# Will this change to a Trainium2 kernel pass its check?

The kernel runs 3 model parts in a row (unet, mamba780, pythia1b) on the 8 cores of one Trainium2 chip. It is written with Tile and Bass and kept as a source tree under src/, which a build step joins into one file. The check builds it, runs it in the instruction-level simulator with the race detector on, and compares the outputs with a reference. The source before the change passes.

## The change

~~~diff
--- a/src/mamba/rows.py
+++ b/src/mamba/rows.py
@@ -3,7 +3,7 @@
 from src.common.roots import by_pool
 from src.mamba.config import CH, EPS, INNER, ROWS
 BLOCKS = (2, 1, 0)
-WHO = "ddaaaaaaa"
+WHO = "daaaaaaaa"
 def residual(k):
     s, p = k.sb, k.pool
     p.wait_ge(k.sem("un.y"), 4)
--- a/src/mamba/ssd.py
+++ b/src/mamba/ssd.py
@@ -1,8 +1,8 @@
 from src.common.kernel import ALU, BF
 from src.mamba.config import HEAD, HEADS, MINE
-INSIDE, CARRIED_PE, CARRIED_DV = {2: 5, 1: 8, 0: 9}, {2: 6, 1: 10}, {2: 11, 1: 13}
-FIRST_DV = {2: 6, 1: 8, 0: 10}
-STATE_DV, STATE_PE, COPIED_DV = {2: 5, 1: 7}, {2: 4, 1: 7}, {2: 9, 1: 12}
+INSIDE, CARRIED_PE, CARRIED_DV = {2: 5, 1: 9, 0: 10}, {2: 6, 1: 8}, {2: 6, 1: 9}
+FIRST_DV = {2: 4, 1: 11, 0: 13}
+STATE_DV, STATE_PE, COPIED_DV = {2: 3, 1: 7}, {2: 4, 1: 7}, {2: 5, 1: 8}
 def heads(ap):
     return ap.rearrange("p (h e) -> p h e", h=HEADS)
 def over(col, c, n):
@@ -18,9 +18,10 @@
     a.copy(s["link"][:], bank[:, 0:384]).then_inc(k.sem("ms.ac"), 1)
     v.wait_ge(k.sem("ms.ac"), 1)
     v.wait_ge(k.sem("mf.ac"), 18)
-    for c in (2, 1, 0):
-        e = s["E"][:, 6 * c : 6 * c + 6]
-        v.tensor_tensor(e, e, s["link"][:, 128 * c : 128 * c + 128].unsqueeze(1).to_broadcast([128, HEADS, 128]), ALU.mult).then_inc(k.sem("ms.dv"), 1)
+    linked(k, 2)
+def linked(k, c):
+    e = k.sb["E"][:, 6 * c : 6 * c + 6]
+    k.dve.tensor_tensor(e, e, k.sb["link"][:, 128 * c : 128 * c + 128].unsqueeze(1).to_broadcast([128, HEADS, 128]), ALU.mult).then_inc(k.sem("ms.dv"), 1)
 def turn(k):
     s, pe, sp = k.sb, k.pe, k.sem("ms.pe")
     b4, b5, eye = k.ps[4][:].bitcast(BF), k.ps[5][:].bitcast(BF), s["eye_bf"]
@@ -47,11 +48,11 @@
     v.tensor_tensor(heads(s["vald2"][:, 1]), turned(k, 1), over(s["f2"], 1, HEAD), ALU.mult).then_inc(dv, 1)
     v.wait_ge(k.sem("ms.ac"), 2)
     v.tensor_tensor(heads(s["vald"][:, 2]), turned(k, 2), over(s["dt"], 2, HEAD), ALU.mult).then_inc(dv, 1)
+def values1(k):
+    k.dve.tensor_tensor(heads(k.sb["vald2"][:, 0]), turned(k, 0), over(k.sb["f2"], 0, HEAD), ALU.mult).then_inc(k.sem("ms.dv"), 1)
 def late_values(k, c):
-    s, v, dv = k.sb, k.dve, k.sem("ms.dv")
-    if c == 1:
-        v.tensor_tensor(heads(s["vald2"][:, 0]), turned(k, 0), over(s["f2"], 0, HEAD), ALU.mult).then_inc(dv, 1)
-    v.tensor_tensor(heads(s["vald"][:, c]), turned(k, c), over(s["dt"], c, HEAD), ALU.mult).then_inc(dv, 1)
+    linked(k, c)
+    k.dve.tensor_tensor(heads(k.sb["vald"][:, c]), turned(k, c), over(k.sb["dt"], c, HEAD), ALU.mult).then_inc(k.sem("ms.dv"), 1)
 def state(k, n, bank):
     s, pe = k.sb, k.pe
     pe.wait_ge(k.sem("ms.dv"), STATE_DV[n])
--- a/src/schedule.py
+++ b/src/schedule.py
@@ -100,49 +100,46 @@
     for x in (1, 2, 3):
         m_conv.taps(k, x)
         m_conv.activate(k, x)
+    proj.gate(k, b[6], 2, "mf.ac", 12)
     k.pe.wait_ge(k.sem("mf.ac"), 16)
     ssd.link(k, b[7])
+    gate.silu(k, 2, b[6])
     ssd.turn(k)
     ssd.values(k)
-    proj.gate(k, b[6], 2, "mf.ac", 12)
-    gate.silu(k, 2, b[6])
-    ssd.late_values(k, 1)
     ssd.state(k, 2, b[0])
     ssd.state_copy(k, 2, b[0])
     ssd.inside(k, 2, b[1])
-    ssd.late_values(k, 0)
     ssd.carried_pe(k, 2, b[2])
     ssd.carried_dve(k, 2, b[2])
-    ssd.state(k, 1, b[3])
-    ssd.inside(k, 1, b[5])
-    ssd.inside(k, 0, b[4])
     gate.gate(k, 2, b[1])
-    ssd.state_copy(k, 1, b[3])
-    rows.spread(k, 0, b[2], (k.sem("ms.dv"), 11))
+    ssd.values1(k)
     gate.turn(k, 2, b[6])
     m_output.partial24(k, b[7])
+    ssd.state(k, 1, b[3])
+    ssd.state_copy(k, 1, b[3])
+    k.pe.wait_ge(k.sem("mg.dv"), 1)
+    m_output.residual_rows(k, b[1], b[2])
     ssd.carried_pe(k, 1, b[0])
-    k.pe.wait_ge(k.sem("mg.dv"), 1)
-    k.pe.wait_ge(k.sem("mr.rx"), 1)
-    m_output.residual_rows(k, b[1], b[2])
-    proj.gate(k, b[3], 1, "ms.dv", 12)
+    ssd.carried_dve(k, 1, b[0])
+    ssd.late_values(k, 1)
+    proj.gate(k, b[3], 1, "ms.dv", 8)
     gate.silu(k, 1, b[3])
-    ssd.carried_dve(k, 1, b[0])
+    ssd.inside(k, 1, b[5])
+    ssd.late_values(k, 0)
     gate.gate(k, 1, b[5])
     m_output.residual_turn(k, b[2])
     proj.gate(k, b[6], 0, "mg.t", 2)
     gate.silu(k, 0, b[6])
+    ssd.inside(k, 0, b[4])
     gate.turn(k, 1, b[3])
     gate.gate(k, 0, b[4])
-    rows.spread(k, 1, b[7], (k.sem("mo.p24"), 1))
-    rows.spread(k, 2, b[1], (k.sem("mo.x"), 3))
-    rows.partial_pe(k, 0, b[0], (k.sem("ms.dv"), 13))
+    rows.partial_pe(k, 0, b[0], (k.sem("ms.dv"), 9))
     rows.copy(k, 0, b[0])
     gate.turn(k, 0, b[6])
+    rows.spread(k, 0, b[7], (k.sem("mo.p24"), 1))
+    rows.spread(k, 1, b[1], (k.sem("mo.x"), 3))
     load_table(k, SQRT)
     rows.squares_send(k)
-    rows.partial_pe(k, 1, b[7], (k.sem("mr.rx"), 2))
-    rows.copy(k, 1, b[7])
     p_prep.gains(k)
 def pythia_layer(k, y1):
     b = k.ps
@@ -151,13 +148,15 @@
     stream.issue(k, pythia.L_PO, pythia.out(k) + pythia.down(k, 0) + pythia.down(k, 1))
     k.pe.wait_ge(k.sem("mg.t"), 4)
     m_output.sum24(k, b[6])
+    rows.partial_pe(k, 1, b[7], (k.sem("mr.rx"), 1))
+    rows.copy(k, 1, b[7])
     rows.partial_pe(k, 2, b[2], (k.sem("mo.x"), 4))
     rows.copy(k, 2, b[2])
     rows.partial_pe(k, 3, b[5], (k.sem("mg.dv"), 2))
     rows.copy(k, 3, b[5])
     rows.partial_send(k, 0)
     p_norm.mean(k, b[6][:, 312:336])
-    rows.partial_pe(k, 4, b[1], (k.sem("mr.rx"), 3))
+    rows.partial_pe(k, 4, b[1], (k.sem("mr.rx"), 2))
     rows.copy(k, 4, b[1])
     rows.squares_scale(k)
     p_norm.variance(k, b[6][:, 336:360])
@@ -182,6 +181,7 @@
     p_qkv.finish(k, b[4][:, 0:96], b[6][:, 0:48], b[0])
     p_attention.scores(k, b[3], b[1])
     p_attention.softmax(k, b[1])
+    rows.spread(k, 2, b[5], rows.copied(k, 3))
     ffn.up(k, b[0], range(0, 4))
     k.pe.wait_ge(k.sem("pq.dv"), 3)
     p_attention.turn(k, b[3], b[4])
~~~

## Review

Nothing has been printed yet beyond the diff, which renumbers the ms.dv and ms.pe thresholds in src/mamba/ssd.py and reorders the calls in src/schedule.py. src/mamba/ssd.py is read here in its state before the change. Which instruction increments ms.dv, ms.pe and ms.ac, in which order, and which waits do inside, carried_pe, carried_dve, state and state_copy hold?

~~~text
$ cat -n src/mamba/ssd.py | sed -n '1,80p'
1	from src.common.kernel import ALU, BF
2	from src.mamba.config import HEAD, HEADS, MINE
3	INSIDE, CARRIED_PE, CARRIED_DV = {2: 5, 1: 8, 0: 9}, {2: 6, 1: 10}, {2: 11, 1: 13}
4	FIRST_DV = {2: 6, 1: 8, 0: 10}
5	STATE_DV, STATE_PE, COPIED_DV = {2: 5, 1: 7}, {2: 4, 1: 7}, {2: 9, 1: 12}
6	def heads(ap):
7	    return ap.rearrange("p (h e) -> p h e", h=HEADS)
8	def over(col, c, n):
9	    return col[:, HEADS * c : HEADS * c + HEADS].unsqueeze(2).to_broadcast([128, HEADS, n])
10	def link(k, bank):
11	    s, pe, a, v = k.sb, k.pe, k.act, k.dve
12	    pe.wait_ge(k.sem("mq.in"), 32)
13	    for c in range(3):
14	        t = slice(128 * c, 128 * c + 128)
15	        mm = pe.matmul(bank[:, t], s["putT"][:, t], s["getT"][:, t])
16	    mm.then_inc(k.sem("ms.pe"), 1)
17	    a.wait_ge(k.sem("ms.pe"), 1)
18	    a.copy(s["link"][:], bank[:, 0:384]).then_inc(k.sem("ms.ac"), 1)
19	    v.wait_ge(k.sem("ms.ac"), 1)
20	    v.wait_ge(k.sem("mf.ac"), 18)
21	    for c in (2, 1, 0):
22	        e = s["E"][:, 6 * c : 6 * c + 6]
23	        v.tensor_tensor(e, e, s["link"][:, 128 * c : 128 * c + 128].unsqueeze(1).to_broadcast([128, HEADS, 128]), ALU.mult).then_inc(k.sem("ms.dv"), 1)
24	def turn(k):
25	    s, pe, sp = k.sb, k.pe, k.sem("ms.pe")
26	    b4, b5, eye = k.ps[4][:].bitcast(BF), k.ps[5][:].bitcast(BF), s["eye_bf"]
27	    pe.wait_ge(k.sem("mc.ac"), 7)
28	    pe.wait_ge(k.sem("mq.in"), 32)
29	    for c in range(3):
30	        for m in range(3):
31	            dst = (b4[:, 512 * c : 512 * c + 384] if c < 2 else b5[:, 0:384])[:, 128 * m : 128 * m + 128]
32	            mm = pe.transpose(dst, s["valT"][:, m, 128 * c : 128 * c + 128], eye[:])
33	        if c == 1:
34	            mm.then_inc(sp, 1)
35	    for c in range(2):
36	        mm = pe.transpose(b5[:, 512 + 128 * c : 640 + 128 * c], s["putT"][:, 128 * c : 128 * c + 128], eye[:])
37	    mm.then_inc(sp, 1)
38	def turned(k, c):
39	    b4, b5 = k.ps[4][:].bitcast(BF), k.ps[5][:].bitcast(BF)
40	    return heads(b4[:, 512 * c : 512 * c + 384] if c < 2 else b5[:, 0:384])
41	def values(k):
42	    s, v, a, sp, dv = k.sb, k.dve, k.act, k.sem("ms.pe"), k.sem("ms.dv")
43	    a.wait_ge(sp, 3)
44	    a.copy(s["put2"][:].rearrange("p c n -> p (c n)"), k.ps[5][:].bitcast(BF)[:, 512:768]).then_inc(k.sem("ms.ac"), 1)
45	    v.wait_ge(sp, 2)
46	    v.tensor_tensor(heads(s["vald3"][:]), turned(k, 0), over(s["f3"], 0, HEAD), ALU.mult).then_inc(dv, 1)
47	    v.tensor_tensor(heads(s["vald2"][:, 1]), turned(k, 1), over(s["f2"], 1, HEAD), ALU.mult).then_inc(dv, 1)
48	    v.wait_ge(k.sem("ms.ac"), 2)
49	    v.tensor_tensor(heads(s["vald"][:, 2]), turned(k, 2), over(s["dt"], 2, HEAD), ALU.mult).then_inc(dv, 1)
50	def late_values(k, c):
51	    s, v, dv = k.sb, k.dve, k.sem("ms.dv")
52	    if c == 1:
53	        v.tensor_tensor(heads(s["vald2"][:, 0]), turned(k, 0), over(s["f2"], 0, HEAD), ALU.mult).then_inc(dv, 1)
54	    v.tensor_tensor(heads(s["vald"][:, c]), turned(k, c), over(s["dt"], c, HEAD), ALU.mult).then_inc(dv, 1)
55	def state(k, n, bank):
56	    s, pe = k.sb, k.pe
57	    pe.wait_ge(k.sem("ms.dv"), STATE_DV[n])
58	    pe.wait_ge(k.sem("ms.ac"), 2)
59	    terms = ((0, s["vald3"][:]), (1, s["vald2"][:, 1])) if n == 2 else ((0, s["vald2"][:, 0]),)
60	    for c, val in terms:
61	        mm = pe.matmul(bank[:, 0:MINE], s["put2"][:, c], val, start=(c == 0), stop=(c == n - 1))
62	    mm.then_inc(k.sem("ms.pe"), 1)
63	def state_copy(k, n, bank):
64	    k.dve.wait_ge(k.sem("ms.pe"), STATE_PE[n])
65	    k.dve.tensor_copy(k.sb[f"S{n}"][:], bank[:, 0:MINE]).then_inc(k.sem("ms.dv"), 1)
66	def inside(k, c, bank):
67	    s, pe = k.sb, k.pe
68	    pe.wait_ge(k.sem("ms.dv"), FIRST_DV[c])
69	    for m in range(3):
70	        pe.matmul(bank[:, 128 * m : 128 * m + 128], s["valT"][:, m, 128 * c : 128 * c + 128], s["dskip"][:, m], start=(m == 0), stop=False, skip_group_check=True)
71	    for h in range(HEADS):
72	        mm = pe.matmul(bank[:, HEAD * h : HEAD * h + HEAD], s["E"][:, 6 * c + h], s["vald"][:, c, HEAD * h : HEAD * h + HEAD],
73	                       start=False, stop=(h == HEADS - 1), skip_group_check=True)
74	    mm.then_inc(k.sem("ms.pe"), 1)
75	def carried_pe(k, c, bank):
76	    k.pe.wait_ge(k.sem("ms.dv"), COPIED_DV[c])
77	    k.pe.matmul(bank[:, 0:MINE], k.sb["getT"][:, 128 * c : 128 * c + 128], k.sb[f"S{c}"][:]).then_inc(k.sem("ms.pe"), 1)
78	def carried_dve(k, c, bank):
79	    k.dve.wait_ge(k.sem("ms.pe"), CARRIED_PE[c])
80	    k.dve.tensor_tensor(heads(k.sb["ysum"][:, c - 1]), heads(bank[:, 0:MINE]), over(k.sb["er"], c, HEAD), ALU.mult).then_inc(k.sem("ms.dv"), 1)
~~~

The lines gave the order: under the new calls ms.dv runs 1 E of chunk 2, 2 vald3, 3 vald2[1], 4 vald[2], 5 S2, 6 ysum[1], then values1 7, S1 8, ysum[0] 9, chunk 1 10 and 11, chunk 0 12 and 13. How does src/schedule.py, named by the diff, place all of these calls and what surrounds them?

~~~text
$ cat -n src/schedule.py | sed -n '72,151p'
72	        proj.dt(k, b[0])
73	        proj.group(k, b[1])
74	        norm.sums(k, b[7])
75	    proj.first(k, b[3], aside)
76	    decay.steps(k, b[0])
77	    norm.spread(k, b[6])
78	    m_conv.pad(k)
79	    m_conv.scale(k, 0)
80	    proj.channels(k, b[4], 128)
81	    decay.cumulate(k, b[0])
82	    m_conv.share(k, b[2])
83	    m_conv.share_send(k, b[2])
84	    decay.fades(k, 0, b[7], "mn.dv", 1)
85	    decay.fades(k, 1, b[0], "md.dv", 8)
86	    decay.fades(k, 2, b[6], "mn.dv", 2)
87	    for x in (1, 2):
88	        m_conv.scale(k, x)
89	    decay.fades(k, 3, b[7], "mf.ac", 4)
90	    decay.fades(k, 4, b[0], "mf.ac", 8)
91	    decay.factors(k)
92	    load_table(k, SILU)
93	    k.pe.wait_ge(k.sem("un.y"), 4)
94	    proj.channels(k, b[5], 256)
95	    m_conv.scale(k, 3)
96	    rows.residual(k)
97	    output.send_rows(k, y0)
98	    stream.issue_by(k.pool, k.sem("w.qkv"), pythia.attention(k, "kv"))
99	    rows.repeat(k)
100	    for x in (1, 2, 3):
101	        m_conv.taps(k, x)
102	        m_conv.activate(k, x)
103	    k.pe.wait_ge(k.sem("mf.ac"), 16)
104	    ssd.link(k, b[7])
105	    ssd.turn(k)
106	    ssd.values(k)
107	    proj.gate(k, b[6], 2, "mf.ac", 12)
108	    gate.silu(k, 2, b[6])
109	    ssd.late_values(k, 1)
110	    ssd.state(k, 2, b[0])
111	    ssd.state_copy(k, 2, b[0])
112	    ssd.inside(k, 2, b[1])
113	    ssd.late_values(k, 0)
114	    ssd.carried_pe(k, 2, b[2])
115	    ssd.carried_dve(k, 2, b[2])
116	    ssd.state(k, 1, b[3])
117	    ssd.inside(k, 1, b[5])
118	    ssd.inside(k, 0, b[4])
119	    gate.gate(k, 2, b[1])
120	    ssd.state_copy(k, 1, b[3])
121	    rows.spread(k, 0, b[2], (k.sem("ms.dv"), 11))
122	    gate.turn(k, 2, b[6])
123	    m_output.partial24(k, b[7])
124	    ssd.carried_pe(k, 1, b[0])
125	    k.pe.wait_ge(k.sem("mg.dv"), 1)
126	    k.pe.wait_ge(k.sem("mr.rx"), 1)
127	    m_output.residual_rows(k, b[1], b[2])
128	    proj.gate(k, b[3], 1, "ms.dv", 12)
129	    gate.silu(k, 1, b[3])
130	    ssd.carried_dve(k, 1, b[0])
131	    gate.gate(k, 1, b[5])
132	    m_output.residual_turn(k, b[2])
133	    proj.gate(k, b[6], 0, "mg.t", 2)
134	    gate.silu(k, 0, b[6])
135	    gate.turn(k, 1, b[3])
136	    gate.gate(k, 0, b[4])
137	    rows.spread(k, 1, b[7], (k.sem("mo.p24"), 1))
138	    rows.spread(k, 2, b[1], (k.sem("mo.x"), 3))
139	    rows.partial_pe(k, 0, b[0], (k.sem("ms.dv"), 13))
140	    rows.copy(k, 0, b[0])
141	    gate.turn(k, 0, b[6])
142	    load_table(k, SQRT)
143	    rows.squares_send(k)
144	    rows.partial_pe(k, 1, b[7], (k.sem("mr.rx"), 2))
145	    rows.copy(k, 1, b[7])
146	    p_prep.gains(k)
147	def pythia_layer(k, y1):
148	    b = k.ps
149	    k.sp.wait_ge(k.sem("mj.pe"), 10)
150	    k.sp.wait_ge(k.sem("mg.r24"), 64)
151	    stream.issue(k, pythia.L_PO, pythia.out(k) + pythia.down(k, 0) + pythia.down(k, 1))
~~~

The ms.dv order of src/mamba/ssd.py also needs its outside readers, and the diff changes WHO in src/mamba/rows.py and moves the spread calls in src/schedule.py. Which semaphores, engines and tiles do spread, partial_pe, copy, copied and squares_send of src/mamba/rows.py use, and what does WHO select?

~~~text
$ cat -n src/mamba/rows.py | sed -n '1,80p'
1	from src.common.exchange import GAIN, deal, on_rank0_wait, to_rank0
2	from src.common.kernel import ALU, AXIS
3	from src.common.roots import by_pool
4	from src.mamba.config import CH, EPS, INNER, ROWS
5	BLOCKS = (2, 1, 0)
6	WHO = "ddaaaaaaa"
7	def residual(k):
8	    s, p = k.sb, k.pool
9	    p.wait_ge(k.sem("un.y"), 4)
10	    deal(k, s["rx"][:, :, 0:1280], s["xt"][:, 0:3], "R (S a) i c -> S a i (R c)", k.sem("mr.x"), k.sem("mg.l"))
11	def repeat(k):
12	    k.pool.wait_ge(k.sem("mr.x"), 16)
13	    k.pool.tensor_copy(k.sb["rx"][:, :, 1280:CH], k.sb["rx"][:, :, 0:256]).then_inc(k.sem("mr.dup"), 1)
14	def spread(k, j, bank, *waits):
15	    s, i = k.sb, BLOCKS[j]
16	    for wait in ((k.sem("mr.dup"), 1), *waits):
17	        k.pe.wait_ge(*wait)
18	    for n in range(3):
19	        mm = k.pe.matmul(bank[32 * n : 32 * n + 32, :], s["eye_bf"][0:ROWS, 0:32], s["rx"][:, i, 512 * n : 512 * n + 512], tile_position=(0, 32 * n))
20	    mm.then_inc(k.sem("mr.sp"), 1)
21	    k.act.wait_ge(k.sem("mr.sp"), j + 1)
22	    k.act.copy(s["rxs"][:, i], bank[0:96, :]).then_inc(k.sem("mr.rx"), 1)
23	def squares_begin(k):
24	    k.pool.memset(k.sb["ssr"][:], 1.0)
25	def squares_send(k):
26	    k.pool.wait_ge(k.sem("mg.sq"), 3)
27	    for n in range(3):
28	        deal(k, k.sb["ssr"][32 * n : 32 * n + ROWS], k.sb["ssq"][:], "R (S a) i -> S a R i", k.sem("mr.s"), k.sem("mg.l"))
29	def squares_scale(k):
30	    v, dv, rs = k.dve, k.sem("mr.dv"), k.sb["rs"][:]
31	    v.wait_ge(k.sem("mr.s"), 48)
32	    v.tensor_reduce(rs, k.sb["ssr"][:].rearrange("p r i -> p i r"), AXIS.X, ALU.add).then_inc(dv, 1)
33	    v.wait_ge(dv, 1)
34	    v.tensor_scalar(rs, rs, 1.0 / INNER, EPS, ALU.mult, ALU.add).then_inc(dv, 1)
35	    k.pool.wait_ge(dv, 2)
36	    by_pool(k, rs).then_inc(k.sem("mr.pool"), 1)
37	def copied(k, x):
38	    return k.sem(f"mr.e{WHO[x]}"), WHO[: x + 1].count(WHO[x])
39	def partial_pe(k, x, bank, *waits):
40	    s, pe, i, n = k.sb, k.pe, BLOCKS[x // 3], x % 3
41	    for wait in ((k.sem("mg.t"), 2 + x // 3), *waits):
42	        pe.wait_ge(*wait)
43	    for m in range(3):
44	        mm = pe.matmul(bank[:], s["gT"][:, m, 128 * i : 128 * i + 128], s["wor"][:, m, 512 * n : 512 * n + 512], start=(m == 0), stop=(m == 2))
45	    mm.then_inc(k.sem("mr.pe"), 1)
46	def copy(k, x, bank):
47	    j, n = x // 3, x % 3
48	    eng = {"a": k.act, "d": k.dve}[WHO[x]]
49	    dst = (k.sb["pb"][:, j] if j < 2 else k.sb["pb2"][:])[:, 512 * n : 512 * n + 512]
50	    eng.wait_ge(k.sem("mr.pe"), x + 1)
51	    (eng.copy if WHO[x] == "a" else eng.tensor_copy)(dst, bank[:]).then_inc(copied(k, x)[0], 1)
52	def partial_send(k, j):
53	    k.pool.wait_ge(k.sem("mr.s"), 48)
54	    for x in range(3 * j, 3 * j + 3):
55	        k.pool.wait_ge(*copied(k, x))
56	    src = k.sb["pb"][:, j] if j < 2 else k.sb["pb2"][:]
57	    deal(k, k.sb["rb"][:, BLOCKS[j]], src, "R (S a) c -> S (R a) c", k.sem(f"mr.r{j}"), k.sem("mr.l"))
58	def finish(k, j, bank, *waits):
59	    s, pe, v, i = k.sb, k.pe, k.dve, BLOCKS[j]
60	    for wait in ((k.sem(f"mr.r{j}"), 16), *waits):
61	        pe.wait_ge(*wait)
62	    for n in range(3):
63	        mm = pe.matmul(bank[32 * n : 32 * n + 32, :], s["pick"][:, 0:32], s["rb"][:, i, 512 * n : 512 * n + 512], tile_position=(0, 32 * n))
64	    mm.then_inc(k.sem("mr.fin"), 1)
65	    for wait in ((k.sem("mr.fin"), j + 1), (k.sem("mr.pool"), 1), (k.sem("mr.rx"), 3)):
66	        v.wait_ge(*wait)
67	    v.scalar_tensor_tensor(s["yb"][0:96, i], bank[0:96, :], s["rs"][:, i : i + 1], s["rxs"][:, i], ALU.mult, ALU.add).then_inc(k.sem("mr.y"), 1)
68	def send(k, dram, j):
69	    out = dram.rearrange("(s a) c -> s a c", s=8)
70	    def moves(r):
71	        return [(out[r, :, 512 * n : 512 * n + 512], k.sb["yb"][32 * n : 32 * n + ROWS, BLOCKS[j]]) for n in range(3)]
72	    k.pool.wait_ge(k.sem("mr.y"), j + 1)
73	    k.act.wait_ge(k.sem("mr.y"), j + 1)
74	    for dst, src in moves(0):
75	        k.act.dma_start(out=dst, in_=src).then_inc(k.sem(f"mo.own{j}"), 16)
76	    to_rank0(k, moves, f"mo.rows{j}")
77	def stored(k, j):
78	    k.pool.wait_ge(k.sem(f"mo.own{j}"), 48)
79	    on_rank0_wait(k, f"mo.rows{j}", GAIN, f"y1.{j}")
~~~

src/mamba/rows.py showed that spread reads rx and eye_bf on PE and writes rxs on ACT, and that finish waits mr.rx 3. The diff moves spread of block 0 beyond pythia softmax, onto bank 5 after copied(k, 3). What does pythia_layer in src/schedule.py put before and after it on PE, ACT and bank 5?

~~~text
$ cat -n src/schedule.py | sed -n '147,226p'
147	def pythia_layer(k, y1):
148	    b = k.ps
149	    k.sp.wait_ge(k.sem("mj.pe"), 10)
150	    k.sp.wait_ge(k.sem("mg.r24"), 64)
151	    stream.issue(k, pythia.L_PO, pythia.out(k) + pythia.down(k, 0) + pythia.down(k, 1))
152	    k.pe.wait_ge(k.sem("mg.t"), 4)
153	    m_output.sum24(k, b[6])
154	    rows.partial_pe(k, 2, b[2], (k.sem("mo.x"), 4))
155	    rows.copy(k, 2, b[2])
156	    rows.partial_pe(k, 3, b[5], (k.sem("mg.dv"), 2))
157	    rows.copy(k, 3, b[5])
158	    rows.partial_send(k, 0)
159	    p_norm.mean(k, b[6][:, 312:336])
160	    rows.partial_pe(k, 4, b[1], (k.sem("mr.rx"), 3))
161	    rows.copy(k, 4, b[1])
162	    rows.squares_scale(k)
163	    p_norm.variance(k, b[6][:, 336:360])
164	    load_table(k, EXP)
165	    rows.partial_pe(k, 5, b[3], (k.sem("mg.t"), 3))
166	    rows.copy(k, 5, b[3])
167	    rows.partial_send(k, 1)
168	    rows.partial_pe(k, 6, b[7], rows.copied(k, 1))
169	    rows.copy(k, 6, b[7])
170	    rows.partial_pe(k, 7, b[0], rows.copied(k, 0))
171	    rows.copy(k, 7, b[0])
172	    p_norm.affine(k, 0, "ha")
173	    p_norm.affine(k, 1, "hm")
174	    p_output.begin(k)
175	    for i, out in enumerate((b[4][:, 0:48], b[4][:, 48:96], b[6][:, 0:48])):
176	        p_qkv.project(k, i, out)
177	    rows.partial_pe(k, 8, b[2], rows.copied(k, 2))
178	    rows.copy(k, 8, b[2])
179	    rows.partial_send(k, 2)
180	    on_rank0_wait(k, "un.rows", GAIN, "y0.ok")
181	    k.pe.wait_ge(*rows.copied(k, 7))
182	    p_qkv.finish(k, b[4][:, 0:96], b[6][:, 0:48], b[0])
183	    p_attention.scores(k, b[3], b[1])
184	    p_attention.softmax(k, b[1])
185	    ffn.up(k, b[0], range(0, 4))
186	    k.pe.wait_ge(k.sem("pq.dv"), 3)
187	    p_attention.turn(k, b[3], b[4])
188	    p_attention.mix(k, b[6])
189	    ffn.up(k, b[0], range(4, 8))
190	    load_table(k, GELU)
191	    ffn.gelu(k, b[0])
192	    for j, bank in ((0, b[2]), (1, b[7])):
193	        rows.finish(k, j, bank, rows.copied(k, 8))
194	        rows.send(k, y1[j], j)
195	    p_output.partial(k, b[1])
196	    p_output.send(k, b[1])
197	def last_rows(k, y1):
198	    b = k.ps
199	    rows.finish(k, 2, b[5])
200	    rows.send(k, y1[2], 2)
201	    p_output.reduce_dve(k)
202	    rows.stored(k, 0)
203	    rows.stored(k, 1)
204	    p_output.rows(k, b[0])
205	    rows.stored(k, 2)
206	    k.pool.wait_ge(k.sem("po.y"), 16)
207	    for n in (3, 4):
208	        k.pool.wait_ge(*sent(k, n))
209	    k.pool.wait_ge(k.sem("mg.l"), 16 * 12)
210	    k.pool.wait_ge(k.sem("mr.l"), 16 * 3)
211	    sends_done(k, 4)
212	def store(k, out, dram):
213	    with k.tc.If(k.rank(k.sp) == 0):
214	        k.nc.sync.dma_start(out=out, in_=dram)
215	def run(k):
216	    arena.place(k, unet.PLAN)
217	    arena.place(k, mamba.PLAN)
218	    arena.place(k, pythia.PLAN)
219	    arena.banks(k)
220	    y0 = k.nc.dram_tensor("y0_rows", [512, 1280], BF)
221	    y1 = [k.nc.dram_tensor(f"y1_rows{j}", [128, 1536], BF) for j in range(3)]
222	    with arena.section(k, "unet"):
223	        unet_layer(k)
224	    with arena.section(k, "mamba", [("y0.ok", [y0]), *((f"y1.{j}", [y1[j]]) for j in range(3))]):
225	        mamba_stream(k, y0)
226	        mamba_layer(k, y0)
~~~

src/mamba/rows.py showed rx written by residual and repeat and read by spread; its lifetime after the diff is open. Where in src/ do rx, rxs, vald, vald2, vald3, link, ysum, E and the mr.rx or ms.dv counts appear, including placement?

~~~text
$ grep -rnE '"(rx|rxs|vald|vald2|vald3|link|ysum|E|S1|wor|mr\.rx|ms\.dv|ms\.pe|mr\.ed|mr\.ea)"' src
src/mamba/output.py:33:            mm = pe.matmul(bank[32 * n : 32 * n + 32, :], s["gT24"][:, m], s["wor"][:, m, 512 * n : 512 * n + 512], start=(m == 0), stop=(m == 2),
src/mamba/decay.py:64:        a.activation(s["E"][:, q], bank[:, 128 * i : 128 * i + 128], ACT.Exp, bias=s["nrl"][:, q : q + 1]).then_inc(fa, 1)
src/mamba/rows.py:10:    deal(k, s["rx"][:, :, 0:1280], s["xt"][:, 0:3], "R (S a) i c -> S a i (R c)", k.sem("mr.x"), k.sem("mg.l"))
src/mamba/rows.py:13:    k.pool.tensor_copy(k.sb["rx"][:, :, 1280:CH], k.sb["rx"][:, :, 0:256]).then_inc(k.sem("mr.dup"), 1)
src/mamba/rows.py:19:        mm = k.pe.matmul(bank[32 * n : 32 * n + 32, :], s["eye_bf"][0:ROWS, 0:32], s["rx"][:, i, 512 * n : 512 * n + 512], tile_position=(0, 32 * n))
src/mamba/rows.py:22:    k.act.copy(s["rxs"][:, i], bank[0:96, :]).then_inc(k.sem("mr.rx"), 1)
src/mamba/rows.py:44:        mm = pe.matmul(bank[:], s["gT"][:, m, 128 * i : 128 * i + 128], s["wor"][:, m, 512 * n : 512 * n + 512], start=(m == 0), stop=(m == 2))
src/mamba/rows.py:65:    for wait in ((k.sem("mr.fin"), j + 1), (k.sem("mr.pool"), 1), (k.sem("mr.rx"), 3)):
src/mamba/rows.py:67:    v.scalar_tensor_tensor(s["yb"][0:96, i], bank[0:96, :], s["rs"][:, i : i + 1], s["rxs"][:, i], ALU.mult, ALU.add).then_inc(k.sem("mr.y"), 1)
src/mamba/gate.py:10:    v.wait_ge(k.sem("ms.pe"), INSIDE[c])
src/mamba/gate.py:14:        v.wait_ge(k.sem("ms.dv"), CARRIED_DV[c])
src/mamba/gate.py:15:        v.tensor_tensor(s["ysum"][:, c - 1], y, s["ysum"][:, c - 1], ALU.add).then_inc(k.sem("mg.dv"), 1)
src/mamba/gate.py:17:        y = s["ysum"][:, c - 1]
src/mamba/plan.py:10:PLAN += pack("MO", 0, [("wor", (P, 3, CH), BF)])
src/mamba/plan.py:11:PLAN += pack("UG", 0, [("rx", (ROWS, 3, CH), BF), ("r24", (96, 2, CH), BF), ("link", (P, 384), BF), ("put2", (P, 2, 128), BF), ("pb", (P, 2, CH), BF),
src/mamba/plan.py:17:    ("E", (P, 18, 128), BF), ("vald", (P, 3, MINE), BF), ("vald2", (P, 2, MINE), BF), ("S1", (P, MINE), BF), ("S2", (P, MINE), BF),
src/mamba/plan.py:18:    ("ysum", (P, 2, MINE), F32)])
src/mamba/plan.py:33:PLAN += pack("MA", 16992, [("rxs", (96, 3, 512), BF)])
src/mamba/plan.py:34:PLAN += pack("MW", 23552, [("vald3", (P, MINE), BF), ("pgs", (32, 384), BF)])
src/mamba/plan.py:60:    return [[(k.sb["wor"][:, m], by[:, m]) for m in range(3)]]
src/mamba/ssd.py:16:    mm.then_inc(k.sem("ms.pe"), 1)
src/mamba/ssd.py:17:    a.wait_ge(k.sem("ms.pe"), 1)
src/mamba/ssd.py:18:    a.copy(s["link"][:], bank[:, 0:384]).then_inc(k.sem("ms.ac"), 1)
src/mamba/ssd.py:22:        e = s["E"][:, 6 * c : 6 * c + 6]
src/mamba/ssd.py:23:        v.tensor_tensor(e, e, s["link"][:, 128 * c : 128 * c + 128].unsqueeze(1).to_broadcast([128, HEADS, 128]), ALU.mult).then_inc(k.sem("ms.dv"), 1)
src/mamba/ssd.py:25:    s, pe, sp = k.sb, k.pe, k.sem("ms.pe")
src/mamba/ssd.py:42:    s, v, a, sp, dv = k.sb, k.dve, k.act, k.sem("ms.pe"), k.sem("ms.dv")
src/mamba/ssd.py:46:    v.tensor_tensor(heads(s["vald3"][:]), turned(k, 0), over(s["f3"], 0, HEAD), ALU.mult).then_inc(dv, 1)
src/mamba/ssd.py:47:    v.tensor_tensor(heads(s["vald2"][:, 1]), turned(k, 1), over(s["f2"], 1, HEAD), ALU.mult).then_inc(dv, 1)
src/mamba/ssd.py:49:    v.tensor_tensor(heads(s["vald"][:, 2]), turned(k, 2), over(s["dt"], 2, HEAD), ALU.mult).then_inc(dv, 1)
src/mamba/ssd.py:51:    s, v, dv = k.sb, k.dve, k.sem("ms.dv")
src/mamba/ssd.py:53:        v.tensor_tensor(heads(s["vald2"][:, 0]), turned(k, 0), over(s["f2"], 0, HEAD), ALU.mult).then_inc(dv, 1)
src/mamba/ssd.py:54:    v.tensor_tensor(heads(s["vald"][:, c]), turned(k, c), over(s["dt"], c, HEAD), ALU.mult).then_inc(dv, 1)
src/mamba/ssd.py:57:    pe.wait_ge(k.sem("ms.dv"), STATE_DV[n])
src/mamba/ssd.py:59:    terms = ((0, s["vald3"][:]), (1, s["vald2"][:, 1])) if n == 2 else ((0, s["vald2"][:, 0]),)
src/mamba/ssd.py:62:    mm.then_inc(k.sem("ms.pe"), 1)
src/mamba/ssd.py:64:    k.dve.wait_ge(k.sem("ms.pe"), STATE_PE[n])
src/mamba/ssd.py:65:    k.dve.tensor_copy(k.sb[f"S{n}"][:], bank[:, 0:MINE]).then_inc(k.sem("ms.dv"), 1)
src/mamba/ssd.py:68:    pe.wait_ge(k.sem("ms.dv"), FIRST_DV[c])
src/mamba/ssd.py:72:        mm = pe.matmul(bank[:, HEAD * h : HEAD * h + HEAD], s["E"][:, 6 * c + h], s["vald"][:, c, HEAD * h : HEAD * h + HEAD],
(51 lines in all)
~~~

The diff calls m_output.residual_rows ahead of carried_pe for chunk 1 and drops the PE wait on mr.rx 1 before it, and src/schedule.py gives it banks 1 and 2. Which waits, engines and tiles do partial24, residual_rows, residual_turn and sum24 hold in src/mamba/output.py?

~~~text
$ cat -n src/mamba/output.py | sed -n '1,70p'
1	from src.common.exchange import to_all
2	from src.common.kernel import ALU, AXIS, BF
3	from src.common.roots import by_act
4	from src.common.stream import loaded
5	from src.common.turn import columns, turn
6	from src.mamba.config import EPS, INNER, LAST
7	from src.mamba.plan import L_O
8	def residual_rows(k, bank_a, bank_b):
9	    s, a = k.sb, k.act
10	    wide, fold, x = bank_a[:].bitcast(BF), bank_b[:].bitcast(BF), s["xrow"]
11	    rows = columns(wide[0:LAST], 8) + columns(fold[0:LAST], 2)
12	    turn(k, [(dst, s["yT"][:, ch, 384 - LAST : 384]) for ch, dst in enumerate(rows)]).then_inc(k.sem("mo.xp"), 1)
13	    by = x[:, 0:1280].rearrange("p (r q) -> p r q", q=160)
14	    a.wait_ge(k.sem("mo.xp"), 1)
15	    a.copy(by[:, :, 0:128], wide[0:LAST, 0:1024].rearrange("p (r q) -> p r q", q=128))
16	    for h in range(2):
17	        a.copy(by[:, :, 128 + h : 160 : 2], fold[0:LAST, 128 * h : 128 * h + 128].rearrange("p (r c) -> p r c", r=8)).then_inc(k.sem("mo.x"), 1)
18	    a.wait_ge(k.sem("mo.x"), 2)
19	    a.copy(x[:, 1280:1536], x[:, 0:256]).then_inc(k.sem("mo.x"), 1)
20	def residual_turn(k, bank):
21	    s, pe, a, x = k.sb, k.pe, k.act, k.sb["xrow"]
22	    turned = bank[:].bitcast(BF)[:, 0 : 12 * LAST]
23	    pe.wait_ge(k.sem("mo.x"), 3)
24	    turn(k, zip(columns(turned, 12, LAST), columns(x[:], 12))).then_inc(k.sem("mo.xp"), 1)
25	    a.wait_ge(k.sem("mo.xp"), 2)
26	    a.copy(s["xres"][:].rearrange("p c t -> p (c t)"), turned).then_inc(k.sem("mo.x"), 1)
27	def partial24(k, bank):
28	    s, pe, a, p = k.sb, k.pe, k.act, k.pool
29	    pe.wait_ge(*loaded(k, L_O))
30	    pe.wait_ge(k.sem("mg.t"), 1)
31	    for m in range(3):
32	        for n in range(3):
33	            mm = pe.matmul(bank[32 * n : 32 * n + 32, :], s["gT24"][:, m], s["wor"][:, m, 512 * n : 512 * n + 512], start=(m == 0), stop=(m == 2),
34	                           tile_position=(0, 32 * n))
35	    mm.then_inc(k.sem("mo.pe24"), 1)
36	    a.wait_ge(k.sem("mo.pe24"), 1)
37	    a.copy(s["p24"][:], bank[0:96, :]).then_inc(k.sem("mo.p24"), 1)
38	    here, sent = k.sem("mg.r24"), k.sem("mg.l")
39	    p.wait_ge(k.sem("mg.sq"), 1)
40	    to_all(k, s["ssg24"][:].unsqueeze(2), s["ssq"][128 - LAST : 128, 2:3], "R p i -> S p R i", here, sent)
41	    p.wait_ge(k.sem("mo.p24"), 1)
42	    for n in range(3):
43	        to_all(k, s["r24"][:, :, 512 * n : 512 * n + 512], s["p24"][32 * n : 32 * n + LAST, :], "R (h a) c -> S (R a) h c", here, sent, h=2)
44	def sum24(k, bank):
45	    s, pe, v, dv = k.sb, k.pe, k.dve, k.sem("mo.dv24")
46	    bank_s = bank[:, 12 * LAST : 13 * LAST]
47	    pe.wait_ge(k.sem("mg.r24"), 64)
48	    for ch in range(12):
49	        for h in range(2):
50	            mm = pe.matmul(bank[:, LAST * ch : LAST * ch + LAST], s["r24"][:, h, 128 * ch : 128 * ch + 128], s["pick"][0:96, 32 + 24 * h : 56 + 24 * h],
51	                           start=(h == 0), stop=(h == 1))
52	    mm.then_inc(k.sem("mo.pe24"), 1)
53	    v.wait_ge(k.sem("mg.r24"), 64)
54	    v.tensor_reduce(s["rs24"][:], s["ssg24"][:], AXIS.X, ALU.add).then_inc(dv, 1)
55	    v.wait_ge(dv, 1)
56	    v.tensor_scalar(s["dgs"][:], s["eye"][0:LAST, 0:LAST], s["rs24"][:], None, ALU.mult).then_inc(dv, 1)
57	    pe.wait_ge(dv, 2)
58	    pe.matmul(bank_s, s["ones_f"][0:LAST, :], s["dgs"][:]).then_inc(k.sem("mo.pe24"), 1)
59	    v.wait_ge(k.sem("mo.pe24"), 3)
60	    v.tensor_scalar(s["rsb"][:], bank_s, 1.0 / INNER, EPS, ALU.mult, ALU.add).then_inc(dv, 1)
61	    by_act(k, s["rsb"][:], dv, 3, k.sem("mo.rs"), 1)
62	    v.wait_ge(dv, 4)
63	    y = bank[:, 0 : 12 * LAST].rearrange("p (c t) -> p c t", t=LAST)
64	    v.tensor_tensor(s["xf"][:], y, s["rsb"][:].unsqueeze(1).to_broadcast([128, 12, LAST]), ALU.mult).then_inc(dv, 1)
65	    v.wait_ge(dv, 5)
66	    v.wait_ge(k.sem("mo.x"), 4)
67	    v.tensor_tensor(s["xT"][:, 0:12], s["xf"][:], s["xres"][:], ALU.add).then_inc(dv, 1)
~~~

src/schedule.py shows the gate calls that interleave with the renumbered ms.dv and ms.pe counts. Which counts do gate.silu, gate.gate and gate.turn in src/mamba/gate.py await, and which tiles and banks do they touch?

~~~text
$ cat -n src/mamba/gate.py | sed -n '1,60p'
1	from src.common.kernel import ACT, ALU, BF
2	from src.common.turn import columns, turn as turn_blocks
3	from src.mamba.config import MINE
4	from src.mamba.ssd import CARRIED_DV, INSIDE
5	def silu(k, c, bank):
6	    k.act.wait_ge(k.sem("mj.pe"), 10 - c)
7	    k.act.activation(k.sb["sz"][:, c], bank[:, 0:MINE], ACT.Silu, scale=k.sb["rst"][:, c : c + 1]).then_inc(k.sem("mg.ac"), 1)
8	def gate(k, c, bank):
9	    s, v, a = k.sb, k.dve, k.act
10	    v.wait_ge(k.sem("ms.pe"), INSIDE[c])
11	    v.wait_ge(k.sem("mg.ac"), 3 - c)
12	    y = bank[:, 0:MINE]
13	    if c:
14	        v.wait_ge(k.sem("ms.dv"), CARRIED_DV[c])
15	        v.tensor_tensor(s["ysum"][:, c - 1], y, s["ysum"][:, c - 1], ALU.add).then_inc(k.sem("mg.dv"), 1)
16	        v.wait_ge(k.sem("mg.dv"), 3 - c)
17	        y = s["ysum"][:, c - 1]
18	    v.tensor_tensor(s["mg"][:, c], y, s["sz"][:, c], ALU.mult).then_inc(k.sem("mg.out"), 1)
19	    a.wait_ge(k.sem("mg.out"), 3 - c)
20	    if c < 2:
21	        a.wait_ge(k.sem("mg.sq"), 2 - c)
22	    a.activation(s["sqj"][:], s["mg"][:, c], ACT.Square, accum_out=s["ssq"][:, c : c + 1]).then_inc(k.sem("mg.sq"), 1)
23	def turn(k, c, bank):
24	    s, pe, v, n = k.sb, k.pe, k.dve, 3 - c
25	    b = bank[:].bitcast(BF)
26	    pe.wait_ge(k.sem("mg.out"), n)
27	    turn_blocks(k, zip(columns(b, 3), columns(s["mg"][:, c], 3))).then_inc(k.sem("mg.pe"), 1)
28	    v.wait_ge(k.sem("mg.pe"), n)
29	    src = b[:, 0:384].rearrange("p (m t) -> p m t", m=3)
30	    gain = s["gcol"][:, 14:17].unsqueeze(2)
31	    if c == 2:
32	        v.tensor_tensor(s["gT24"][:, :, 0:24], src[:, :, 104:128], gain.to_broadcast([128, 3, 24]), ALU.mult).then_inc(k.sem("mg.t"), 1)
33	    v.tensor_tensor(s["gT"][:, :, 128 * c : 128 * c + 128], src, gain.to_broadcast([128, 3, 128]), ALU.mult).then_inc(k.sem("mg.t"), 1)
~~~

src/schedule.py issues L_PO after mj.pe 10 and mg.r24 64, while inside of chunk 0 now follows proj.gate 0 on PE; output.py:12-19 shows mo.x 3 follows the reads of bank 1. src/mamba/plan.py places rx, link, E, vald and rxs. At which offsets do they lie, and who shares them?

~~~text
$ cat -n src/mamba/plan.py | sed -n '1,75p'
1	from concourse import bass
2	from src.common.arena import pack
3	from src.common.kernel import BF, F32, P
4	from src.mamba.config import CH, CHUNKS, EXTRA, HEADS, INNER, LAST, MINE, ROWS, SHARE, STATE
5	from src.unet.plan import LOADS as UNET_LOADS
6	KC = CHUNKS + EXTRA
7	PLAN = pack("CONST", 4096, [("tri", (P, 128), F32), ("ones_f", (P, 128), F32), ("mask4", (P, 512), BF), ("mask_f", (P, 512), F32)])
8	PLAN += pack("MW", 0, [("wu", (P, KC, MINE), BF), ("wz", (P, KC, MINE), BF), ("wpg", (P, KC, 2 * SHARE), BF), ("wpi", (P, CHUNKS, 2 * SHARE), BF), ("wdt", (P, KC, HEADS), BF)])
9	PLAN += pack("CONST", 1632, [("tri_bf", (P, 128), BF), ("dah", (P, 18), BF), ("dal", (P, 18), BF), ("gT24", (P, 3, 32), BF)])
10	PLAN += pack("MO", 0, [("wor", (P, 3, CH), BF)])
11	PLAN += pack("UG", 0, [("rx", (ROWS, 3, CH), BF), ("r24", (96, 2, CH), BF), ("link", (P, 384), BF), ("put2", (P, 2, 128), BF), ("pb", (P, 2, CH), BF),
12	                       ("ssg24", (LAST, 8), F32), ("ssr", (96, 8, 3), F32)])
13	PLAN += pack("UG", 9216, [("yb", (P, 3, 512), BF)])
14	PLAN += pack("UG", 15360, [("p24", (96, 512), BF)])
15	PLAN += pack("MA", 7680, [("rb", (P, 3, CH), BF)])
16	PLAN += pack("UA", 6400, [
17	    ("E", (P, 18, 128), BF), ("vald", (P, 3, MINE), BF), ("vald2", (P, 2, MINE), BF), ("S1", (P, MINE), BF), ("S2", (P, MINE), BF),
18	    ("ysum", (P, 2, MINE), F32)])
19	PLAN += pack("UA", 19456, [("wcol", (P, 10), BF), ("pick", (P, 112), BF)])
20	PLAN += pack("UA", 2560, [("xrow", (LAST, CH), BF), ("xres", (P, 12, LAST), BF)])
21	PLAN += pack("MA", 0, [("sq", (P, CHUNKS, 384), BF)])
22	PLAN += pack("MA", 0, [("pga", (32, 384), F32), ("pgm", (32, 384), F32)])
23	PLAN += pack("MA", 0, [("sz", (P, 3, MINE), BF), ("mg", (P, 3, MINE), BF), ("gT", (P, 3, 384), BF), ("sqj", (P, MINE), BF)])
24	PLAN += pack("MA", 7680, [("Rb", (P, 384), F32), ("uS", (P, 4, 392), BF), ("valT", (P, 3, 384), BF), ("putT", (P, 384), BF), ("getT", (P, 384), BF)])
25	PLAN += pack("MA", 16992, [
26	    ("dg", (P, 12, 128), BF), ("dpg", (P, 4, 32), BF), ("dskip", (P, 3, 128), BF),
27	    ("mvrow", (17, 128), BF), ("trow", (4, 512), BF), ("tpg", (4, 2 * SHARE), BF), ("brow3", (1, 18), BF), ("gcol", (P, 17), F32), ("tapc", (P, 16), F32), ("b18", (P, 18), F32), ("skc", (P, 3), F32), ("rst", (P, 3), F32),
28	    ("dx", (P, 18), F32), ("dl", (P, 18), F32), ("dt", (P, 18), F32), ("da", (P, 18), F32), ("na", (P, 6), F32), ("nrl", (P, 18), F32),
29	    ("tot", (P, 18), F32), ("er", (P, 18), F32), ("de", (P, 18), F32), ("et", (P, 18), F32), ("ssq", (P, 3), F32),
30	    ("rs", (96, 3), F32), ("rs24", (24, 1), F32), ("pickx", (P, 112), F32),
31	    ("f2", (P, 12), F32), ("f3", (P, 6), F32)])
32	PLAN += pack("UG", 12288, [("pb2", (P, CH), BF)])
33	PLAN += pack("MA", 16992, [("rxs", (96, 3, 512), BF)])
34	PLAN += pack("MW", 23552, [("vald3", (P, MINE), BF), ("pgs", (32, 384), BF)])
35	FIRST = UNET_LOADS
36	L_U, L_UX, L_KP, L_Z, L_ZX, L_O = range(FIRST, FIRST + 6)
37	LOADS = FIRST + 6
38	def _rows(dst, src):
39	    by = src.rearrange("(r q) n -> r q n", q=160)
40	    return [(dst[:, 0:8], src.rearrange("(r q) n -> q r n", q=160)[0:128])] + [(dst[:, 8 + h], by[:, 128 + h : 160 : 2]) for h in range(2)]
41	def _extra(dst, src):
42	    last = src[1408:1440].rearrange("(c h) n -> c h n", h=2)
43	    return [(dst[:, 10], src[1280:1408]), (dst[0:96, 11], src[1440:1536]), (dst[0:16, 12:14], last)]
44	def loads(k):
45	    mine = k.ins["mamba780_w_u"][:, bass.ds(k.rank(k.sp) * MINE, MINE)]
46	    return [[_rows(dst, src[0:1280]), _extra(dst, src)] for dst, src in ((k.sb["wu"], mine), (k.sb["wz"], k.ins["mamba780_w_z"]))]
47	def shared(k, eng, x):
48	    return [x[:, bass.ds(k.rank(eng) * SHARE + at, SHARE)] for at in (INNER, INNER + STATE)]
49	def shared_loads(k):
50	    out = []
51	    for b, src in enumerate(shared(k, k.pool, k.ins["mamba780_w_u"])):
52	        dst = k.sb["wpg"][:, :, SHARE * b : SHARE * b + SHARE]
53	        out += _rows(dst, src[0:1280]) + _extra(dst, src)
54	    return out
55	def dt_loads(k):
56	    dst, src = k.sb["wdt"], k.ins["mamba780_w_dt"]
57	    return _rows(dst, src[0:1280]) + _extra(dst, src)
58	def output_loads(k):
59	    by = k.ins["mamba780_w_o"].rearrange("(m p) n -> p m n", p=128)
60	    return [[(k.sb["wor"][:, m], by[:, m]) for m in range(3)]]
61	def vectors(k):
62	    s, ins = k.sb, {x: k.ins[f"mamba780_{x}"] for x in ("g_a", "taps", "dt_bias", "a_log", "skip", "g_o")}
63	    g, r = ins["g_a"], s["mvrow"]
64	    by = g[0:1280].rearrange("(r q) -> r q", q=160)
65	    out = [(r[0:8, :], by[:, 0:128], False)]
66	    out += [(r[8 + h : 9 + h, :].rearrange("o (r c) -> o r c", r=8), by[:, 128 + h : 160 : 2].unsqueeze(0), True) for h in range(2)]
67	    out += [(r[10:11, :], g[1280:1408].unsqueeze(0), False), (r[11:12, 0:96], g[1440:1536].unsqueeze(0), False)]
68	    out += [(r[12 + h : 13 + h, 0:16], g[1408 + h : 1440 : 2].unsqueeze(0), True) for h in range(2)]
69	    out += [(r[14:17, :], ins["g_o"].rearrange("(m p) -> m p", p=128), False)]
70	    mine = ins["taps"][:, bass.ds(k.rank(k.act) * MINE, MINE)]
71	    out += [(s["trow"][:, 0:384], mine, False)] + [(s["tpg"][:, SHARE * b : SHARE * b + SHARE], x, False) for b, x in enumerate(shared(k, k.act, ins["taps"]))]
72	    return out + [(s["brow3"][:, 6 * i : 6 * i + 6], ins[x].unsqueeze(0), False) for i, x in enumerate(("dt_bias", "a_log", "skip"))]
~~~

The earlier grep of tile names stopped at 40 lines and did not show the pythia side. Which groups and offsets does src/pythia place, and does src/pythia name an own bank through k.ps?

~~~text
$ grep -rnE 'pack\(|PLAN|k\.ps\[|^    \("|stream\.|L_[A-Z]+|LAST_USE' src/pythia
src/pythia/output.py:6:from src.pythia.plan import L_DN0, L_DN1, L_PO
src/pythia/output.py:16:    pe.wait_ge(ring(k, L_PO), TURN * (L_PO // RING + 1))
src/pythia/output.py:21:    for load in (L_DN0, L_DN1):
src/pythia/plan.py:3:from src.mamba.plan import L_KP, LOADS as MAMBA_LOADS
src/pythia/plan.py:5:PLAN = pack("PK", 0, [("kT", (P, 2, TOK, 128), BF), ("pwq", (P, CHUNKS, HEAD), BF), ("pwk", (P, CHUNKS, HEAD), BF), ("pwv", (P, CHUNKS, HEAD), BF),
src/pythia/plan.py:7:PLAN += pack("MA", 0, [("kp", (P, TOK, HEAD), BF)])
src/pythia/plan.py:8:PLAN += pack("UW", 0, [("wup", (P, CHUNKS, 128 * UP), BF)])
src/pythia/plan.py:9:PLAN += [("wdown", (P, UP, 2048), BF, "MW", 0), ("pwo", (P, 2, 2048), BF, "MW", 32768)]
src/pythia/plan.py:10:PLAN += pack("SPARE", 3584, [("prow", (NROWS, 128), BF), ("pcol", (P, NROWS), F32), ("rot", (64, 64), BF)])
src/pythia/plan.py:11:PLAN += pack("UA", 1280, [("y2row", (TOK, 2048), BF)])
src/pythia/plan.py:12:PLAN += pack("UA", 6400, [
src/pythia/plan.py:13:    ("xT", (P, CHUNKS, TOK), BF), ("ha", (P, CHUNKS, TOK), BF), ("hm", (P, CHUNKS, TOK), BF), ("pgain", (P, 4, CHUNKS, TOK), BF), ("pt1", (P, CHUNKS, TOK), BF),
src/pythia/plan.py:14:    ("xf", (P, OWN, TOK), F32), ("xsq", (P, OWN, TOK), BF), ("xh", (P, OWN, TOK), BF), ("rsb", (P, TOK), F32), ("lnm", (P, TOK), F32), ("lnr", (P, TOK), F32),
src/pythia/plan.py:15:    ("dgs", (TOK, TOK), F32), ("qk", (P, 2, 2, TOK), BF), ("vT", (P, 2, TOK), F32), ("prod", (P, 2, TOK), F32), ("sS", (P, TOK), F32),
src/pythia/plan.py:16:    ("pe1", (TOK, 130), BF), ("pT", (P, TOK), BF), ("dg2", (TOK, 2, TOK), F32), ("rp", (P, 2, TOK), F32), ("mixT", (P, 2, TOK), BF),
src/pythia/plan.py:17:    ("upb", (P, UP, TOK), F32), ("hid", (P, UP, TOK), BF), ("eye8", (P, 128), BF)])
src/pythia/plan.py:18:PLAN += pack("MA", 0, [("rv", (P, 8, 2 * TOK), F32), ("po", (P, CHUNKS, TOK), F32), ("ysl", (P, 2, TOK), F32),
src/pythia/plan.py:20:L_VP, L_UP0, L_UP1, L_PO, L_DN0, L_DN1 = range(MAMBA_LOADS, MAMBA_LOADS + 6)
src/pythia/attention.py:4:from src.pythia.plan import L_VP
src/pythia/attention.py:50:    pe.wait_ge(ring(k, L_VP), TURN * (L_VP // RING + 1))
src/pythia/ffn.py:4:from src.pythia.plan import L_UP0, L_UP1
src/pythia/ffn.py:8:    for load in (L_UP0, L_UP1):
src/pythia/prep.py:5:from src.pythia.plan import L_KP
src/pythia/prep.py:32:    pe.wait_ge(ring(k, L_KP), TURN * (L_KP // RING + 1))
~~~

With CH 1536 by the three 512 slices, src/mamba/plan.py:11-14 puts rx at 0 to 9216, r24 to 15360, link to 16128, put2 to 16640; p24 spans 15360 to 16384, so link and put2[:,0] share bytes with it. The pythia grep showed no k.ps index and no UG placement. What does arena, called by schedule.py:216-224, do with overlaps?

~~~text
$ cat -n src/common/arena.py | sed -n '1,80p'
1	from contextlib import contextmanager
2	from src.common.kernel import BF, F32, P
3	BASE, END = 16640, 229344
4	SIZES = dict(CONST=8192, UW=33280, UG=23040, UA=19968, MO=9216, PK=49152, MA=27648, MW=29696, YT=7680, SPARE=4832)
5	START, _at = {}, BASE
6	for _name, _size in SIZES.items():
7	    START[_name] = _at
8	    _at += _size
9	assert _at <= END and not any(x % 256 for x in START.values()), START
10	def pack(region, byte, tensors):
11	    rows = []
12	    for name, shape, dtype in tensors:
13	        size = 2 if dtype == BF else 4
14	        for n in shape[1:]:
15	            size *= n
16	        rows.append((name, shape, dtype, region, byte))
17	        byte += (size + 31) // 32 * 32
18	    assert byte <= SIZES[region], (region, name, byte)
19	    return rows
20	def place(k, plan):
21	    for name, shape, dtype, region, byte in plan:
22	        k.sb[name] = k.nc.alloc_sbuf_tensor_at(name, list(shape), dtype, offset=START[region] + byte)
23	def banks(k):
24	    for i in range(8):
25	        k.ps[i] = k.nc.alloc_psum_tensor(f"bank{i}", [P, 512], F32)
26	@contextmanager
27	def section(k, name, ready=(), engines=("pe", "act", "dve", "pool", "sp")):
28	    k.sb.touched, k.ps.touched, done = frozenset(), frozenset(), {}
29	    with k.tc.tile_critical(name=name, done=done):
30	        yield
31	        tiles = [t[:] for t in (*(k.sb[n] for n in sorted(k.sb.touched)), *(k.ps[i] for i in sorted(k.ps.touched)))]
32	        for e in engines:
33	            fin = k.sem(f"{name}.{e}")
34	            getattr(k, e).nop().then_inc(fin, 1)
35	            done[(fin, 1)] = tiles
36	        for sem, tensors in ready:
37	            done[(k.sem(sem), 1)] = [t[:] for t in tensors]
~~~

The lines so far did not show what the detector reports for the overlap of p24 with link and put2. How do docs describe race detection, overlapping addresses and reads of bytes that another tensor holds?

~~~text
$ grep -rnE '[Rr]ace|overlap|uninit|stale|unwritten' docs
(library or docs, not printed)
~~~

The bytes per partition of rx and r24 rest on CH. The order of the p24 copy against late reads of link rests on who awaits mo.p24, mo.pe24 or mo.xp. What are those constants, and where in src/ is each of these semaphores awaited?

~~~text
$ grep -rnE 'mo\.p24|mo\.pe24|mo\.xp|mg\.sq|"ms\.ac"|^(CH|ROWS|P|MINE|LAST|INNER|HEADS|HEAD|CHUNKS|EXTRA)\b.*=|^[A-Z, ]+ = [0-9]|"p24"|"put2"' src
src/mamba/norm.py:4:GATHER = 4
src/mamba/config.py:1:POS, BLOCKS, CH, INNER, STATE = 384, 3, 1536, 3072, 128
src/mamba/config.py:2:HEADS, HEAD = 6, 64
src/mamba/config.py:3:MINE = HEADS * HEAD
src/mamba/config.py:4:LAST = 24
src/mamba/config.py:5:ROWS = 16
src/mamba/config.py:6:CHUNKS = 10
src/mamba/config.py:7:EXTRA = 4
src/mamba/config.py:10:EPS = 1e-5
src/mamba/output.py:12:    turn(k, [(dst, s["yT"][:, ch, 384 - LAST : 384]) for ch, dst in enumerate(rows)]).then_inc(k.sem("mo.xp"), 1)
src/mamba/output.py:14:    a.wait_ge(k.sem("mo.xp"), 1)
src/mamba/output.py:24:    turn(k, zip(columns(turned, 12, LAST), columns(x[:], 12))).then_inc(k.sem("mo.xp"), 1)
src/mamba/output.py:25:    a.wait_ge(k.sem("mo.xp"), 2)
src/mamba/output.py:35:    mm.then_inc(k.sem("mo.pe24"), 1)
src/mamba/output.py:36:    a.wait_ge(k.sem("mo.pe24"), 1)
src/mamba/output.py:37:    a.copy(s["p24"][:], bank[0:96, :]).then_inc(k.sem("mo.p24"), 1)
src/mamba/output.py:39:    p.wait_ge(k.sem("mg.sq"), 1)
src/mamba/output.py:41:    p.wait_ge(k.sem("mo.p24"), 1)
src/mamba/output.py:43:        to_all(k, s["r24"][:, :, 512 * n : 512 * n + 512], s["p24"][32 * n : 32 * n + LAST, :], "R (h a) c -> S (R a) h c", here, sent, h=2)
src/mamba/output.py:52:    mm.then_inc(k.sem("mo.pe24"), 1)
src/mamba/output.py:58:    pe.matmul(bank_s, s["ones_f"][0:LAST, :], s["dgs"][:]).then_inc(k.sem("mo.pe24"), 1)
src/mamba/output.py:59:    v.wait_ge(k.sem("mo.pe24"), 3)
src/mamba/rows.py:26:    k.pool.wait_ge(k.sem("mg.sq"), 3)
src/mamba/gate.py:21:        a.wait_ge(k.sem("mg.sq"), 2 - c)
src/mamba/gate.py:22:    a.activation(s["sqj"][:], s["mg"][:, c], ACT.Square, accum_out=s["ssq"][:, c : c + 1]).then_inc(k.sem("mg.sq"), 1)
src/mamba/plan.py:11:PLAN += pack("UG", 0, [("rx", (ROWS, 3, CH), BF), ("r24", (96, 2, CH), BF), ("link", (P, 384), BF), ("put2", (P, 2, 128), BF), ("pb", (P, 2, CH), BF),
src/mamba/plan.py:14:PLAN += pack("UG", 15360, [("p24", (96, 512), BF)])
src/mamba/conv.py:4:LEFT = 8
src/mamba/ssd.py:18:    a.copy(s["link"][:], bank[:, 0:384]).then_inc(k.sem("ms.ac"), 1)
src/mamba/ssd.py:19:    v.wait_ge(k.sem("ms.ac"), 1)
src/mamba/ssd.py:44:    a.copy(s["put2"][:].rearrange("p c n -> p (c n)"), k.ps[5][:].bitcast(BF)[:, 512:768]).then_inc(k.sem("ms.ac"), 1)
src/mamba/ssd.py:48:    v.wait_ge(k.sem("ms.ac"), 2)
src/mamba/ssd.py:58:    pe.wait_ge(k.sem("ms.ac"), 2)
src/mamba/ssd.py:61:        mm = pe.matmul(bank[:, 0:MINE], s["put2"][:, c], val, start=(c == 0), stop=(c == n - 1))
src/mamba/prep.py:7:NVEC = 14
src/pythia/config.py:1:TOK, CH, PAST, HEAD, FF = 24, 2048, 128, 256, 8192
src/pythia/config.py:2:CHUNKS = CH // 128
src/pythia/config.py:3:OWN = 12
src/pythia/config.py:5:ROT = 32
src/pythia/config.py:6:EPS = 1e-5
(56 lines in all)
~~~

src/common/arena.py:13-22 places tiles at fixed bytes and adds no wait for an overlap. CH is 1536 by src/mamba/config.py:1. The printed lines of the grep show a wait on mo.p24 by Pool; the diff also passes mo.p24 1 to rows.spread(k, 0, b[7]), chunk block 2, where PE awaits it. Which result does the check give for p24 over link and put2?

## Verdict

1. The change moves state 1 and the E products of chunks 1 and 0 behind partial24.
2. Counts: ms.dv runs link 1, values 4, S2 5, ysum[1] 6, vald2[0] 7, S1 8, ysum[0] 9, then 11 and 13. ms.pe ends 7, 8, 9, 10. The new tables in ssd.py match; no cycle was found in the calls read.
3. rows: copy 1 moves to ACT, and copied() derives counts from WHO. Spreads wait mo.p24 1, mo.x 3 and copied(3). finish 2 on bank 5 has no direct PE wait for the ACT copy of spread 2; open, likely ordered through gelu. Later reads of rx: no pythia placement in UG was printed.
4. Memory, plan.py:11-14: rx 3*1536*2 = 9216 bytes, r24 2*1536*2 = 6144, so link starts at 15360 and ends at 16128; put2[:,0] ends at 16384. p24 starts at 15360 and ends at 15360 + 512*2 = 16384. It covers the bytes of both, on 96 partitions. arena.py:13-22 adds no ordering.
5. Before, link was read by ms.dv 3, and state 1 stood ahead of partial24 on PE. Both preceded the p24 write (output.py:37).
6. Now state 1 reads put2[:,0] on PE after partial24, waiting only ms.dv 7 and ms.ac 2. linked 1 and 0 read link on DVE after ms.pe 8. Neither wait covers the ACT copy to p24. This fires: data race; wrong values would also follow.

Forecast: data race.

## The check

~~~text
tile_stack_unet_mamba780_pythia1b.py: 39 modules, 1948 lines
E   concourse.bass_interp.WorkerRaceCondition: Worker process crashed during simulation: 1 (exit code 1), 2 (exit code 1), 4 (exit code 1), 7 (exit code 1), 8 (exit code 1)
E   Worker 1 raised bass_rust.RaceCondition: Single-core race (core 0)
E   WRITE(timed_kernel/p24_167) without proper synchronization with prior op READ(timed_kernel/put2_162) which is PE instruction #1040, but this WRITE is only synchronized with PE instructions through #1039.
E   Prior Instruction I-2399 :  PE Matmult wait:S[ms_ac]>=2 out=[dt.float32@bank3_set:[[512, 128], [1, 384]]] in=[dt.bfloat16@timed_kernel/vald2_171_set:[[768, 128], [1, 384]], dt.bfloat16@timed_kernel/put2_162_set:[[256, 128], [1, 128]]] start_tensor_calc=True stop_tensor_calc=True tile_size=(128, 128) tile_position=(0, 0)  update:S[ms_pe]++1 layer=timed_kernel
E   Current Instruction I-2390 : ACT TensorCopy wait:S[mo_pe24]>=1 out=[dt.bfloat16@timed_kernel/p24_167_set:[[512, 96], [1, 512]]] in=[dt.float32@bank7_set:[[512, 96], [1, 512]]]  update:S[mo_p24]++1 layer=timed_kernel
E   Prior READ AP: PhysicalAccessPattern(ap=[[256, 128], [1, 128]], offset=0, dtype=dt.bfloat16, dynamic_ap_info=None, memref='timed_kernel/put2_162', memsetref='timed_kernel/put2_162_set', shape_register=None, bass_ap=None)
E   Current WRITE AP: PhysicalAccessPattern(ap=[[512, 96], [1, 512]], offset=0, dtype=dt.bfloat16, dynamic_ap_info=None, memref='timed_kernel/p24_167', memsetref='timed_kernel/p24_167_set', shape_register=None, bass_ap=None)
E   Shadow view of prior READ:614
E   Shadow view of current WRITE:1711
E   Prior Instruction Traceback:
E     File "test_sim_stack_unet_mamba780_pythia1b.py", line 1161, in test_tile_stack_unet_mamba780_pythia1b
E       _rtest()
E     File "test_sim_stack_unet_mamba780_pythia1b.py", line 867, in test_tile_stack_unet_mamba780_pythia1b
E       _ret = tile_stack_unet_mamba780_pythia1b_kernel(tc, ins, outs)
E     File "src/main.py:9, in tile_stack_unet_mamba780_pythia1b_kernel
E       schedule__run(common_kernel__Kernel(tc, ins, outs))
E     File "src/schedule.py:226, in schedule__run
E       schedule__mamba_layer(k, y0)
E     File "src/schedule.py:118, in schedule__mamba_layer
E       mamba_ssd__state(k, 1, b[3])
E     File "src/mamba/ssd.py:62, in mamba_ssd__state
E       mm = pe.matmul(bank[:, 0:mamba_config__MINE], s["put2"][:, c], val, start=(c == 0), stop=(c == n - 1))
E   Current Instruction Traceback:
E     File "test_sim_stack_unet_mamba780_pythia1b.py", line 1161, in test_tile_stack_unet_mamba780_pythia1b
E       _rtest()
E     File "test_sim_stack_unet_mamba780_pythia1b.py", line 867, in test_tile_stack_unet_mamba780_pythia1b
E       _ret = tile_stack_unet_mamba780_pythia1b_kernel(tc, ins, outs)
E     File "src/main.py:9, in tile_stack_unet_mamba780_pythia1b_kernel
E       schedule__run(common_kernel__Kernel(tc, ins, outs))
E     File "src/schedule.py:226, in schedule__run
E       schedule__mamba_layer(k, y0)
E     File "src/schedule.py:117, in schedule__mamba_layer
E       mamba_output__partial24(k, b[7])
E     File "src/mamba/output.py:37, in mamba_output__partial24
E       a.copy(s["p24"][:], bank[0:96, :]).then_inc(k.sem("mo.p24"), 1)
E   caused by RuntimeError: in instruction I-2390: OpDebugInfo(OpDebugInfoData { op_name: None, tensorizer_id: None, filename: Some("tile_stack_unet_mamba780_pythia1b.py"), lineno: Some(665), bass_funcname: Some("mamba_output__partial24"), kernel_name: Some("test_tile_stack_unet_mamba780_pythia1b:timed_kernel"), 
E   (The other workers' errors are in this exception's `raised`, and on stderr.)
1 failed
~~~

## Finding the cause

The output answers data race: the ACT write of p24 is unordered with the PE read of put2 in state 1. link has the same exposure on DVE. A disjoint home for link and put2 would be one cure. Which groups of every plan sit in UG, and at which bytes?

~~~text
$ grep -rnE '"UG"|"link"|"pb"|"put2"' src
src/mamba/rows.py:49:    dst = (k.sb["pb"][:, j] if j < 2 else k.sb["pb2"][:])[:, 512 * n : 512 * n + 512]
src/mamba/rows.py:56:    src = k.sb["pb"][:, j] if j < 2 else k.sb["pb2"][:]
src/mamba/plan.py:11:PLAN += pack("UG", 0, [("rx", (ROWS, 3, CH), BF), ("r24", (96, 2, CH), BF), ("link", (P, 384), BF), ("put2", (P, 2, 128), BF), ("pb", (P, 2, CH), BF),
src/mamba/plan.py:13:PLAN += pack("UG", 9216, [("yb", (P, 3, 512), BF)])
src/mamba/plan.py:14:PLAN += pack("UG", 15360, [("p24", (96, 512), BF)])
src/mamba/plan.py:32:PLAN += pack("UG", 12288, [("pb2", (P, CH), BF)])
src/mamba/ssd.py:18:    a.copy(s["link"][:], bank[:, 0:384]).then_inc(k.sem("ms.ac"), 1)
src/mamba/ssd.py:24:    k.dve.tensor_tensor(e, e, k.sb["link"][:, 128 * c : 128 * c + 128].unsqueeze(1).to_broadcast([128, HEADS, 128]), ALU.mult).then_inc(k.sem("ms.dv"), 1)
src/mamba/ssd.py:45:    a.copy(s["put2"][:].rearrange("p c n -> p (c n)"), k.ps[5][:].bitcast(BF)[:, 512:768]).then_inc(k.sem("ms.ac"), 1)
src/mamba/ssd.py:62:        mm = pe.matmul(bank[:, 0:MINE], s["put2"][:, c], val, start=(c == 0), stop=(c == n - 1))
src/unet/plan.py:16:    ("gA", (P, CHUNKS, POS), BF, "UG", 0),
src/unet/plan.py:17:    ("gB", (P, CHUNKS, POS), BF, "UG", 10240),
src/unet/plan.py:53:    ("pt", (P, 2, 4, 512), BF, "UG", 0),
~~~

The race message names p24 against put2, and the later bytes of UG hold pb. The unet tenants gA, gB and pt were printed with their offsets, but not the values of POS and CHUNKS that size gA and gB. Which unet tiles lie in UG at bytes 19712 to 20992, the start of pb[:,1], and what are their sizes?

~~~text
$ cat -n src/unet/plan.py | sed -n '1,60p'
1	from concourse import bass
2	from src.common.kernel import BF, F32, P
3	from src.unet.config import CHUNKS, MINE, POS
4	PLAN = [
5	    ("eye", (P, 128), F32, "CONST", 0),
6	    ("groups", (P, 512), BF, "CONST", 512),
7	    ("groups_f", (P, 512), F32, "UA", 14944),
8	    ("eye_bf", (P, 128), BF, "CONST", 2560),
9	    ("ones_bf", (P, 128), BF, "CONST", 2816),
10	    ("wc1", (P, CHUNKS, 3, MINE), BF, "UW", 0),
11	    ("wc2", (P, CHUNKS, 3, MINE), BF, "UW", 9600),
12	    ("wq", (P, CHUNKS, 192), BF, "UW", 19200),
13	    ("wk", (P, CHUNKS, 192), BF, "UW", 23040),
14	    ("wv", (P, CHUNKS, MINE), BF, "UW", 26880),
15	    ("wo", (P, CHUNKS, MINE), BF, "UW", 30080),
16	    ("gA", (P, CHUNKS, POS), BF, "UG", 0),
17	    ("gB", (P, CHUNKS, POS), BF, "UG", 10240),
18	    ("xt", (P, 4, MINE), BF, "UA", 0),
19	    ("x0", (P, 512), BF, "UA", 1280),
20	    ("x1", (P, 128), BF, "UA", 2304),
21	    ("xn0", (P, 512), F32, "UA", 2560),
22	    ("xn1", (P, 128), F32, "UA", 4608),
23	    ("h0", (P, 512), BF, "UA", 5120),
24	    ("h1", (P, 128), BF, "UA", 6144),
25	    ("vrow", (16, MINE), BF, "UA", 6400),
26	    ("vrow4", (16, 128), BF, "UA", 6720),
27	    ("vec", (P, 11, 2), F32, "UA", 6976),
28	    ("gn_st", (P, 12), F32, "UA", 7072),
29	    ("gn_mv", (P, 4), F32, "UA", 7136),
30	    ("gn_gm", (P, 4), F32, "UA", 7168),
31	    ("gn_hi", (P, 4), BF, "CONST", 1536),
32	    ("gn_lo", (P, 4), BF, "CONST", 1568),
33	    ("gn_ms", (P, 2), F32, "CONST", 1600),
34	    ("gn_sc", (P, 2), F32, "UA", 7200),
35	    ("gn_bi", (P, 2), F32, "UA", 7232),
36	    ("brow", (4, 128), BF, "UA", 7264),
37	    ("brv", (1, MINE), BF, "UA", 7520),
38	    ("bcol", (P, 4), F32, "UA", 7840),
39	    ("bvb", (P, MINE), F32, "UA", 7872),
40	    ("q0", (P, 512), BF, "UA", 8512),
41	    ("k0", (P, 512), BF, "UA", 9536),
42	    ("qs", (P, 256), BF, "UA", 10560),
43	    ("ks", (P, 512), BF, "UA", 11072),
44	    ("v0", (P, 4, MINE), BF, "UA", 12096),
45	    ("negm", (P, 3, 4), BF, "UA", 13376),
46	    ("mrow", (P, 512), BF, "UA", 13408),
47	    ("mrowc", (P, 256), BF, "UA", 14432),
48	    ("rec0", (P, 512), F32, "UA", 14944),
49	    ("rec1", (P, 128), F32, "UA", 16992),
50	    ("inv64", (P, 128), BF, "CONST", 3072),
51	    ("warm", (P, 512), BF, "MA", 26496),
52	    ("neghalf", (P, 128), F32, "CONST", 3456),
53	    ("pt", (P, 2, 4, 512), BF, "UG", 0),
54	    ("ptc", (P, 4, 512), BF, "MA", 12288),
55	    ("yT", (P, CHUNKS, 384), BF, "YT", 0),
56	]
57	L_C1, L_C2, L_Q, L_K, L_QS, L_KS = 0, 2, 5, 6, 7, 8
58	LOADS = 9
59	def _rows(dst, src):
60	    by = src.rearrange("(r q) n -> r q n", q=160)
~~~

The trace left open which section owns the tiles that mamba reuses. The start of the schedule was not printed. Which unet instructions and which first mamba instructions in src/schedule.py run ahead of link?

~~~text
$ cat -n src/schedule.py | sed -n '22,100p'
22	    prep.columns_begin(k)
23	    rows.squares_begin(k)
24	    prep.masks(k)
25	    conv.block1(k)
26	    load.late_dmas(k)
27	    after_gather(k, 0, k.act)
28	    prep.dmas(k)
29	    warm(k, 27, k.ps[7])
30	    conv.convolve1(k)
31	    after_gather(k, 0, k.sp)
32	    stream.issue(k, unet.L_C2, unet.taps(k, 2, TAPS) + q[:1])
33	    conv.block2(k)
34	    after_sends(k, 1, k.sp, k.act)
35	    stream.issue(k, unet.L_K, key[:1] + q[1:] + key[1:])
36	    stream.issue_by(k.act, k.sem("w.v"), unet.value(k))
37	    stream.issue_by(k.act, k.sem("w.o"), unet.out(k))
38	    warm(k, 25, k.ps[0])
39	    conv.convolve2(k)
40	    after_sends(k, 1, k.pool)
41	    stream.issue_by(k.pool, k.sem("w.qkv"), pythia.attention(k, "q"))
42	    conv.block3(k)
43	    after_gather(k, 2, k.sp)
44	    first, later = mamba.loads(k)
45	    stream.issue(k, mamba.L_U, first + pythia.early(k) + later + mamba.output_loads(k))
46	    after_gather(k, 2, k.pool)
47	    stream.issue_by(k.pool, k.sem("w.dt"), mamba.dt_loads(k))
48	    stream.issue_by(k.pool, k.sem("w.dt"), mamba.shared_loads(k))
49	    prep.columns(k, k.ps[7])
50	    prep.diagonals(k)
51	    warm(k, 24, k.ps[5])
52	    attention.run(k, p_prep.dmas)
53	    conv.send(k, 3, "gB")
54	    k.pe.wait_ge(k.sem("un.h"), 8)
55	    p_prep.keys(k, range(0, 3), (k.ps[4], k.ps[5]), k.ps[7])
56	    prep.gains(k)
57	    warm(k, 3, k.ps[7])
58	    output.project(k)
59	    prep.late_gains(k)
60	    p_prep.columns(k, k.ps[6])
61	    p_prep.keys(k, range(3, 6), (k.ps[0], k.ps[1]), k.ps[7])
62	def mamba_stream(k, y0):
63	    after_gather(k, 4, k.sp)
64	    stream.issue(k, pythia.L_VP, pythia.values(k) + pythia.up(k, 0) + pythia.up(k, 1))
65	    output.own_rows(k, y0)
66	def mamba_layer(k, y0):
67	    b = k.ps
68	    k.pe.wait_ge(k.sem("pk.ac"), 6)
69	    norm.squares(k)
70	    output.turn_rows(k, b[5])
71	    def aside(k):
72	        proj.dt(k, b[0])
73	        proj.group(k, b[1])
74	        norm.sums(k, b[7])
75	    proj.first(k, b[3], aside)
76	    decay.steps(k, b[0])
77	    norm.spread(k, b[6])
78	    m_conv.pad(k)
79	    m_conv.scale(k, 0)
80	    proj.channels(k, b[4], 128)
81	    decay.cumulate(k, b[0])
82	    m_conv.share(k, b[2])
83	    m_conv.share_send(k, b[2])
84	    decay.fades(k, 0, b[7], "mn.dv", 1)
85	    decay.fades(k, 1, b[0], "md.dv", 8)
86	    decay.fades(k, 2, b[6], "mn.dv", 2)
87	    for x in (1, 2):
88	        m_conv.scale(k, x)
89	    decay.fades(k, 3, b[7], "mf.ac", 4)
90	    decay.fades(k, 4, b[0], "mf.ac", 8)
91	    decay.factors(k)
92	    load_table(k, SILU)
93	    k.pe.wait_ge(k.sem("un.y"), 4)
94	    proj.channels(k, b[5], 256)
95	    m_conv.scale(k, 3)
96	    rows.residual(k)
97	    output.send_rows(k, y0)
98	    stream.issue_by(k.pool, k.sem("w.qkv"), pythia.attention(k, "kv"))
99	    rows.repeat(k)
100	    for x in (1, 2, 3):
~~~

UG has gA, gB, pt and the mamba tiles, and unet widths still rest on POS. Bytes 20480 to 21760 inside pb[:,1] look free, likely behind gB. What are POS and CHUNKS of unet?

~~~text
$ grep -rnE = src/unet/config.py
1:POS, CH, HEADS, HEAD = 512, 1280, 20, 64
2:MINE = CH // 8
3:CHUNKS = 10
4:CUT = 256
5:TAPS = (1, 0, 2)
6:EIGHT, PAIRS = ("core_a", "core_b", "hbm"), ("core_a", "core_b")
7:VECTORS = ("g_r1", "b_r1", "b_c1c", "time", "g_r2", "b_r2", "b_c2c", "g_at", "b_at", "b_o")
8:G1, B1, S1, TIME, G2, B2, S2, GA, BA, BO, ZERO = range(11)
9:SHARD = {"unet_x": (None, EIGHT), "unet_w_c1": (None, None, EIGHT), "unet_w_c2": (None, None, EIGHT)}
10:SHARD |= {f"unet_w_{x}": (None, PAIRS) for x in "qkv"} | {f"unet_b_{x}": (PAIRS,) for x in "qkv"}
11:SHARD |= {"unet_w_o": (None, EIGHT)} | {f"unet_{x}": (EIGHT,) for x in VECTORS if x != "time"} | {"unet_time": (None, EIGHT)}
~~~

Bank 5 has an open hazard between the ACT copy of spread 2 and finish 2 on PE. Which waits on PE in src/pythia follow softmax, and which engine writes pgain over the bytes of E in prep.py?

~~~text
$ grep -rnE '^def |wait_ge|then_inc|pgain' src/pythia
src/pythia/norm.py:4:def total(k, src, out):
src/pythia/norm.py:8:    mm.then_inc(k.sem("pn.pe"), 1)
src/pythia/norm.py:9:def mean(k, sums):
src/pythia/norm.py:12:    pe.wait_ge(k.sem("mo.dv24"), 6)
src/pythia/norm.py:14:    k.act.wait_ge(k.sem("mo.dv24"), 6)
src/pythia/norm.py:15:    k.act.copy(s["xT"][:, OWN:CHUNKS], s["xT"][:, 0 : CHUNKS - OWN]).then_inc(k.sem("pn.ac"), 1)
src/pythia/norm.py:16:    v.wait_ge(k.sem("pn.pe"), 1)
src/pythia/norm.py:17:    v.tensor_scalar(s["lnm"][:], sums, 1.0 / CH, None, ALU.mult).then_inc(dv, 1)
src/pythia/norm.py:18:    v.wait_ge(dv, 1)
src/pythia/norm.py:19:    v.tensor_tensor(xf[:], x, s["lnm"][:].unsqueeze(1).to_broadcast([128, OWN, TOK]), ALU.subtract).then_inc(dv, 1)
src/pythia/norm.py:20:    v.wait_ge(dv, 2)
src/pythia/norm.py:21:    v.tensor_tensor(s["xsq"][:], xf[:], xf[:], ALU.mult).then_inc(dv, 1)
src/pythia/norm.py:22:def variance(k, sums):
src/pythia/norm.py:24:    k.pe.wait_ge(dv, 3)
src/pythia/norm.py:26:    v.wait_ge(k.sem("pn.pe"), 2)
src/pythia/norm.py:27:    v.tensor_scalar(s["lnr"][:], sums, 1.0 / CH, EPS, ALU.mult, ALU.add).then_inc(dv, 1)
src/pythia/norm.py:29:    v.wait_ge(dv, 5)
src/pythia/norm.py:30:    v.tensor_tensor(s["xh"][:], s["xf"][:], s["lnr"][:].unsqueeze(1).to_broadcast([128, OWN, TOK]), ALU.mult).then_inc(dv, 1)
src/pythia/norm.py:31:def affine(k, i, out):
src/pythia/norm.py:34:    v.wait_ge(k.sem("pg.dv"), 4)
src/pythia/norm.py:35:    v.wait_ge(k.sem("pn.dv"), 6)
src/pythia/norm.py:37:        v.wait_ge(k.sem("pn.h"), 4)
src/pythia/norm.py:39:        v.tensor_tensor(t[:, a:b], x[:, 0 : b - a], s["pgain"][:, 2 * i, a:b], ALU.mult).then_inc(done, 1)
src/pythia/norm.py:40:        v.wait_ge(done, 2 * n + 1)
src/pythia/norm.py:41:        v.tensor_tensor(h[:, a:b], t[:, a:b], s["pgain"][:, 2 * i + 1, a:b], ALU.add).then_inc(done, 1)
src/pythia/output.py:7:def begin(k):
src/pythia/output.py:8:    k.dve.tensor_scalar(k.sb["eye8"][:], k.sb["eye"][:], 0.125, None, ALU.mult).then_inc(k.sem("po.dv"), 1)
src/pythia/output.py:10:    k.dve.tensor_tensor(b[:, B_O : B_O + 2], b[:, B_O : B_O + 2], b[:, B_DOWN : B_DOWN + 2], ALU.add).then_inc(k.sem("po.dv"), 1)
src/pythia/output.py:11:def partial(k, bank):
src/pythia/output.py:13:    pe.wait_ge(k.sem("po.dv"), 1)
src/pythia/output.py:14:    pe.wait_ge(k.sem("pn.ac"), 1)
src/pythia/output.py:16:    pe.wait_ge(ring(k, L_PO), TURN * (L_PO // RING + 1))
src/pythia/output.py:17:    pe.wait_ge(k.sem("pa.dv"), 11)
src/pythia/output.py:22:        pe.wait_ge(ring(k, load), TURN * (load // RING + 1))
src/pythia/output.py:23:    pe.wait_ge(k.sem("pf.ac"), 1)
src/pythia/output.py:28:    mm.then_inc(k.sem("po.pe"), 1)
src/pythia/output.py:29:def send(k, bank):
src/pythia/output.py:31:    v.wait_ge(k.sem("po.pe"), 1)
src/pythia/output.py:32:    v.tensor_copy(s["po"][:].rearrange("p c t -> p (c t)"), bank[:, 0 : TOK * CHUNKS]).then_inc(dv, 1)
src/pythia/output.py:33:    p.wait_ge(dv, 3)
(145 lines in all)
~~~

schedule.py runs ffn.gelu and p_output.partial between spread 2 and finish 2, which may order bank 5. What do up and gelu in src/pythia/ffn.py wait for, and which engine evaluates gelu?

~~~text
$ cat -n src/pythia/ffn.py | sed -n '1,45p'
1	from src.common.kernel import ACT, ALU
2	from src.common.stream import RING, TURN, ring
3	from src.pythia.config import B_UP, CHUNKS, TOK, UP
4	from src.pythia.plan import L_UP0, L_UP1
5	def up(k, bank, blocks):
6	    s, pe = k.sb, k.pe
7	    pe.wait_ge(k.sem("pn.m"), 4)
8	    for load in (L_UP0, L_UP1):
9	        pe.wait_ge(ring(k, load), TURN * (load // RING + 1))
10	    for j in blocks:
11	        for ch in range(CHUNKS):
12	            mm = pe.matmul(bank[:, TOK * j : TOK * j + TOK], s["wup"][:, ch, 128 * j : 128 * j + 128], s["hm"][:, ch], start=(ch == 0), stop=(ch == 15))
13	    if UP - 1 in blocks:
14	        mm.then_inc(k.sem("pf.pe"), 1)
15	def gelu(k, bank):
16	    s, v, a = k.sb, k.dve, k.act
17	    v.wait_ge(k.sem("pf.pe"), 1)
18	    bias = s["pcol"][:, B_UP : B_UP + UP].unsqueeze(2).to_broadcast([128, UP, TOK])
19	    v.tensor_tensor(s["upb"][:], bank[:, 0 : TOK * UP].rearrange("p (j t) -> p j t", t=TOK), bias, ALU.add).then_inc(k.sem("pf.dv"), 1)
20	    a.wait_ge(k.sem("pf.dv"), 1)
21	    a.activation(s["hid"][:], s["upb"][:], ACT.Gelu_apprx_tanh).then_inc(k.sem("pf.ac"), 1)
~~~

POS 512 and CHUNKS 10 end gB at 10240 + 10*512*2 = 20480. Bank 5 is ordered: the Gelu on ACT follows the spread copy, and partial awaits pf.ac 1 on PE. The pgain writer was cut off. Which engine writes pgain in prep.py, and what does it await?

~~~text
$ grep -rnE '^def |pgain|wait_ge|then_inc' src/pythia/prep.py
7:def dmas(k):
11:        k.act.dma_start(out=s["prow"][at : at + n, :], in_=ins[f"pythia1b_{name}"].rearrange("(k p) -> k p", p=128)).then_inc(ld, 16)
15:            k.act.dma_start(out=s["prow"][row : row + 1, half : half + ROT], in_=ins[f"pythia1b_{name}"]).then_inc(ld, 16)
16:def columns(k, bank):
19:    pe.wait_ge(k.sem("pp.ld"), 16 * NVEC)
20:    pe.transpose(b[:, 0:NROWS], s["prow"][:], s["eye_bf"][0:NROWS, 0:NROWS]).then_inc(k.sem("pp.pe"), 1)
21:    v.wait_ge(k.sem("pp.pe"), 1)
22:    v.tensor_copy(s["pcol"][:], b[:, 0:NROWS]).then_inc(dv, 1)
24:    v.wait_ge(dv, 1)
25:    v.tensor_scalar(sin[32:64], sin[32:64], -1.0, None, ALU.mult).then_inc(dv, 1)
26:    v.tensor_scalar(rot[:], eye[0:64, 0:64], cos[0:64], None, ALU.mult).then_inc(dv, 1)
27:    v.wait_ge(dv, 3)
28:    v.scalar_tensor_tensor(rot[:, 0:32], eye[0:64, 32:64], sin[0:64], rot[:, 0:32], ALU.mult, ALU.add).then_inc(dv, 1)
29:    v.scalar_tensor_tensor(rot[:, 32:64], eye[0:64, 0:32], sin[0:64], rot[:, 32:64], ALU.mult, ALU.add).then_inc(dv, 1)
30:def keys(k, groups, banks, spare):
32:    pe.wait_ge(ring(k, L_KP), TURN * (L_KP // RING + 1))
36:            pe.wait_ge(ka, g - 1)
39:        mm.then_inc(kp, 1)
41:        a.wait_ge(kp, g + 1)
42:        a.activation(s["kT"][:, m, b0 : b0 + 8].rearrange("p b s -> p (b s)"), bank, ACT.Copy, scale=SCALE).then_inc(ka, 1)
43:def gains(k):
46:        k.dve.tensor_copy(k.sb["pgain"][:, i], src).then_inc(k.sem("pg.dv"), 1)
~~~

The grep answers that DVE writes pgain with no wait of its own; gate 0 stands ahead on DVE with ms.pe 10, after inside 0. No hazard was found there. The patch moves link and put2 to UG bytes 20480 to 21760. Does the check then find p24, link and put2 apart, and every later access ordered?

The detector names the write of p24 (output.py:37, ACT) against the read of put2 by the state 1 matmul (ssd.py:62, PE). src/mamba/plan.py places p24 at UG bytes 15360 to 16384, over link (15360 to 16128) and put2[:,0] (16128 to 16384). The change put ssd.state(k, 1, b[3]) behind m_output.partial24 in src/schedule.py; the ACT copy waits only mo.pe24 1, which comes before that matmul. The link products of chunks 1 and 0 on DVE, moved to late_values, are exposed too. Cure: link and put2 move to 20480 to 21760, past the end of gB and inside pb[:,1]. The first writes there are copies 3 and 4 on ACT, after mr.pe 4; PE has by then passed state 1 and ms.dv 13.

~~~diff
--- a/src/mamba/plan.py
+++ b/src/mamba/plan.py
@@ -8,8 +8,9 @@
 PLAN += pack("MW", 0, [("wu", (P, KC, MINE), BF), ("wz", (P, KC, MINE), BF), ("wpg", (P, KC, 2 * SHARE), BF), ("wpi", (P, CHUNKS, 2 * SHARE), BF), ("wdt", (P, KC, HEADS), BF)])
 PLAN += pack("CONST", 1632, [("tri_bf", (P, 128), BF), ("dah", (P, 18), BF), ("dal", (P, 18), BF), ("gT24", (P, 3, 32), BF)])
 PLAN += pack("MO", 0, [("wor", (P, 3, CH), BF)])
-PLAN += pack("UG", 0, [("rx", (ROWS, 3, CH), BF), ("r24", (96, 2, CH), BF), ("link", (P, 384), BF), ("put2", (P, 2, 128), BF), ("pb", (P, 2, CH), BF),
-                       ("ssg24", (LAST, 8), F32), ("ssr", (96, 8, 3), F32)])
+PLAN += pack("UG", 0, [("rx", (ROWS, 3, CH), BF), ("r24", (96, 2, CH), BF)])
+PLAN += pack("UG", 16640, [("pb", (P, 2, CH), BF), ("ssg24", (LAST, 8), F32), ("ssr", (96, 8, 3), F32)])
+PLAN += pack("UG", 20480, [("link", (P, 384), BF), ("put2", (P, 2, 128), BF)])
 PLAN += pack("UG", 9216, [("yb", (P, 3, 512), BF)])
 PLAN += pack("UG", 15360, [("p24", (96, 512), BF)])
 PLAN += pack("MA", 7680, [("rb", (P, 3, CH), BF)])
~~~

The check likely passes. p24 no longer shares bytes with link or put2, pb, ssg24 and ssr keep their offsets, and the copies into pb[:,1] come after the last reads of link and put2. The remaining risk is a second hazard of the reordered calls that the first race had hidden.

~~~text
tile_stack_unet_mamba780_pythia1b.py: 39 modules, 1949 lines
Relative error of output 0 in the simulator: 2.766e-03
Relative error of output 1 in the simulator: 4.561e-03
Relative error of output 2 in the simulator: 5.539e-03
1 passed
~~~

## Why

In src/mamba/plan.py, p24 took UG bytes 15360 to 16384, which also held link and put2[:,0]. The change put ssd.state for n = 1, whose PE matmul reads put2[:,0], behind partial24, while the ACT copy into p24 awaited mo.pe24 1, an increment from before that read. The first run stopped with a RaceCondition naming this write and this read. The link products of chunks 1 and 0 on DVE had also moved behind partial24; no run isolates that exposure, since one patch moved both tiles to bytes 20480 to 21760, and the next run passed.

In these versions, link and put2 sharing bytes with a tile that an ACT copy overwrites held where their last reads came before the PE matmul whose increment that copy awaited, and failed where a PE read of put2 came after it.

Read before the verdict: src/mamba/ssd.py:1-80, src/schedule.py:72-151, src/mamba/rows.py:1-80, src/schedule.py:147-226, src/mamba/output.py:1-70, src/mamba/gate.py:1-60, src/mamba/plan.py:1-75, src/common/arena.py:1-80.
